# Will this change to a Trainium2 kernel pass its check?

The kernel runs 3 model parts in a row (wan, longf, mobilellm) on the 8 cores of one Trainium2 chip. It is written with Tile and Bass and kept as a source tree under src/, which a build step joins into one file. The check builds it, runs it in the instruction-level simulator with the race detector on, and compares the outputs with a reference. The source before the change passes.

## The change

~~~diff
--- a/src/schedule.py
+++ b/src/schedule.py
@@ -14,7 +14,7 @@
 from src.wan import weights as w_weights
 from src.wan.tokens import own, rows_of
 FIRST, LAST = w_plan.STAGES[0], m_plan.STAGES[-1]
-GROUPS_OF_LOADS = ("load_a", "load_c0", *(f"load_x{i}" for i in range(4)), "load_b", "load_c", "load_d", "load_e", "load_f", "load_g", "load_h", "load_i", "load_j", "load_k", "load_l")
+GROUPS_OF_LOADS = ("load_a", "load_c0", "load_x0", "load_x1", "load_b", "load_c", "load_d", "load_e", "load_f", "load_g", "load_h", "load_i", "load_j", "load_k", "load_l")
 def begin(kit):
     sync, act = (kit.nc.sync, kit.pid_sp), (kit.nc.scalar, kit.pid_act)
     with section(kit, "loads") as s:
@@ -23,7 +23,6 @@
         s.prefetch(1, kit.nc.sync)
         mod.load_vectors(kit, s, kit.nc.sync)
         norm.load(kit, s, 0, act, sync)
-        norm.load(kit, s, 1, act, sync)
         consts.load_halves(kit, s, kit.nc.sync)
 def late_loads(kit):
     with section(kit, "late loads") as s:
--- a/src/wan/attention.py
+++ b/src/wan/attention.py
@@ -4,7 +4,7 @@
 from src.common.lines import section
 from src.wan import config as C, memkv, mod
 HEAT = ((6, 4), (7, 4), (6, 3))
-REFILL = (1, "w_co3")
+REFILL = (1, "w_co0")
 def unit(kit, s, n):
     sb, (h, i) = kit.sb, divmod(n, C.TILES)
     o = kit.bank(6 + n % 2)[:, 0:128]
--- a/src/wan/memkv.py
+++ b/src/wan/memkv.py
@@ -2,7 +2,7 @@
 from src.wan import config as C
 from src.wan.bias import bias_row
 def feature_major(kit):
-    return kit.sb["x_tile0"][:].rearrange("p (k f) -> p k f", f=128)
+    return kit.sb["x_half0"][:, 0, :].rearrange("p (k f) -> p k f", f=128)
 def project(kit, s, name, psum):
     mem_t = feature_major(kit)
     bias_row(kit, psum, f"b_{name}")
@@ -25,7 +25,7 @@
         s.act.did(nc.scalar.activation(feature_major(kit)[:, 4 * q:4 * q + 4, :], kit.bank16(4 + q)[:, 0:512].rearrange("p (a b) -> p a b", a=4), ACT.Copy))
         s.touch(s.act, 4 + q)
     s.finish(s.pe, sb["mem"], sb["ident"])
-    s.finish(s.act, sb["x_tile0"])
+    s.finish(s.act, sb["x_half0"])
 def keys(kit, s, psum):
     nc, sb = kit.nc, kit.sb
     project(kit, s, "ck", psum)
--- a/src/wan/norm.py
+++ b/src/wan/norm.py
@@ -5,15 +5,15 @@
 from src.common.warm import warm
 from src.wan import bias, config as C, mod
 from src.wan.tokens import half
-def load(kit, s, i, *queues):
-    x = kit.sb[f"x_tile{i}"]
+def load(kit, s, piece, *queues):
+    x = kit.sb[f"x_half{piece}"]
     for j, (engine, pid) in enumerate(queues):
-        s.load(f"load_x{i}", x, half(x[:].unsqueeze(1), kit.ins["wan_x"], pid % 2, i, 1)[j::len(queues)], engine)
+        s.load(f"load_x{piece}", x, half(x, kit.ins["wan_x"], pid % 2, 2 * piece, 2)[j::len(queues)], engine)
 def load_rope(kit, s, engine, pid):
     for name in ("cos", "sin"):
         s.load("load_d", kit.sb[name], half(kit.sb[name], kit.ins[f"wan_{name}"], pid % 2, 0, 4), engine)
 def tile(kit, i):
-    return kit.sb[f"x_tile{i}"][:]
+    return kit.sb[f"x_half{i // 2}"][:, i % 2, :]
 class Measure:
     def __init__(self, kit, s):
         self.kit, self.s, self.roots = kit, s, {}
@@ -29,6 +29,8 @@
     def divide(self, i):
         self.s.dve.after(self.s.act, self.roots[i])
         normalize(self.s, tile(self.kit, i), tile(self.kit, i), self.st[i][:, 18:19], self.st[i][:, 20:21])
+        if i % 2:
+            self.s.finish(self.s.dve, self.kit.sb[f"x_half{i // 2}"])
 def measure(kit):
     nc, sb = kit.nc, kit.sb
     with mod.spread_first(kit):
@@ -36,13 +38,12 @@
             x = Measure(kit, s)
             mod.condition(kit, s)
             nc.scalar.preload_act_table_set(EXP_SET)
-            mod.vectors(kit, s)
             rows = mod.first(kit, s)
             s.sp.after(s.act, rows)
-            for i in (2, 3):
-                load(kit, s, i, (nc.sync, kit.pid_sp), (nc.scalar, kit.pid_act))
+            load(kit, s, 1, (nc.sync, kit.pid_sp), (nc.scalar, kit.pid_act))
+            s.prefetch(2)
             bias.load(kit, s)
-            s.prefetch(2)
+            mod.vectors(kit, s)
             for i in range(2):
                 x.root(i, x.look(i))
             for i in range(2):
@@ -52,7 +53,7 @@
             s.load("load_b", sb["mem"], [(sb["mem"][:], kit.ins["wan_mem"][:, :])])
             consts.load_pick(kit, s, nc.sync, kit.pid_sp)
             stats = [sb[f"ln_stat{i}"] for i in range(2)]
-            s.finish(s.dve, *stats, *(sb[f"x_tile{i}"] for i in range(2)))
+            s.finish(s.dve, *stats)
             s.finish(s.act, *stats, sb["eps6"])
 class Turned:
     def __init__(self, kit, s):
@@ -60,11 +61,11 @@
     def begin(self):
         kit, s = self.kit, self.s
         warm(kit, s, 0, 9)
+        ready = mod.apply_first(kit, s, kit.bank(1)[:, 0:24])
         for a in range(2):
             for k in range(C.KT):
                 self.turn(0, k, (a,))
-        ready = mod.apply_first(kit, s, kit.bank(1)[:, 0:24])
-        s.refill(s.act, ready, "w_o4")
+        s.refill(s.act, ready, "w_o0")
         return ready
     def bank(self, b, k):
         return 4 + k % 4 if b else 2 + k // 2
@@ -81,7 +82,7 @@
     def modulate(self, b, k, line):
         nc, sb, p = self.kit.nc, self.kit.sb, self.psum(b, k)
         scale, shift, out = sb["mod"][:, 12 + k:13 + k], sb["mod"][:, k:k + 1], sb[f"h_t{b}"][:, k, :]
-        line.after(self.s.pe, self.turned[b, k])
+        line.after(self.s.pe, self.turned[b, k if b else k | 1])
         if line is self.s.dve:
             n = line.did(nc.vector.tensor_scalar(out=out, in0=p, scalar1=scale, scalar2=shift, op0=ALU.mult, op1=ALU.add))
         else:
@@ -93,8 +94,8 @@
     def finish(self):
         s, sb = self.s, self.kit.sb
         stats = [sb[f"ln_stat{i}"] for i in (2, 3)]
-        s.finish(s.pe, *(sb[f"x_tile{i}"] for i in range(C.TILES)), sb["ident"], sb["ident_f"], sb["halves"], sb["mod_a_rows"], sb["heat"])
-        s.finish(s.dve, sb["mod"], sb["h_t0"], sb["h_t1"], *(sb[f"x_tile{i}"] for i in (2, 3)), *stats)
+        s.finish(s.pe, sb["x_half0"], sb["x_half1"], sb["ident"], sb["ident_f"], sb["halves"], sb["mod_a_rows"], sb["heat"])
+        s.finish(s.dve, sb["mod"], sb["h_t0"], sb["h_t1"], *stats)
         s.finish(s.act, sb["mod"], sb["h_t0"], sb["h_t1"], *stats, sb["eps6"])
 def rope_tables(kit, s):
     nc, sb = kit.nc, kit.sb
--- a/src/wan/output.py
+++ b/src/wan/output.py
@@ -16,11 +16,12 @@
     left = act.n
     s.claim(dve, sb["x1"], sb["x1_b"], sb["q2"], *(sb[f"q2_t{c}"] for c in range(3)))
     s.claim(act, *(sb[f"x1_t{c}"] for c in range(3)), sb["cq"], sb["p2"], sb["p2_t"])
-    w.all(2, 8)
+    w.all(2, 9)
+    arrived = pe.did(w.last)
     dve.after(act, gated)
-    ends = [w.end(i, 8) for i in range(len(PARTS))]
+    ends = [w.end(i, 9) for i in range(len(PARTS))]
     w.drop(hold=True)
-    s.refill(pe, ends[0])
+    s.refill(pe, arrived)
     ready = []
     for i, end in enumerate(ends):
         cols = w.columns(i)
--- a/src/wan/plan.py
+++ b/src/wan/plan.py
@@ -14,7 +14,7 @@
     ("brow", [128, D], BF, "w_attn", "w_cq"), ("brow_g", [128, 768], BF, "w_mod", "w_qkv"),
     ("g_q", [128, G], BF, "w_mod", "w_qkv"), ("g_k", [128, G], BF, "w_mod", "w_qkv"), ("g_ck", [128, G], BF, "w_mod", "w_qkv"),
     ("g_cq", [128, D], BF, "w_attn", "w_cq"),
-    *((f"x_tile{i}", [128, D], BF, "w_mod", "w_q" if i else "w_qkv") for i in range(TILES)), *((f"ln_stat{i}", [128, 21], F32, "w_mod", "w_q") for i in range(TILES)), *((f"h_t{b}", [128, KT, 256], BF, "w_q", "w_qkv") for b in range(2)),
+    *((f"x_half{j}", [128, 2, D], BF, "w_mod", "w_q" if j else "w_qkv") for j in range(2)), *((f"ln_stat{i}", [128, 21], F32, "w_mod", "w_q") for i in range(TILES)), *((f"h_t{b}", [128, KT, 256], BF, "w_q", "w_qkv") for b in range(2)),
     ("cos", [128, TILES, 64], BF, "w_mod", "w_q"), ("sin", [128, TILES, 64], BF, "w_mod", "w_q"),
     ("cos2", [128, TILES, 64, 2], BF, "w_q", "w_qkv"), ("sin2", [128, TILES, 64, 2], BF, "w_q", "w_qkv"),
     ("raw", [128, 2, G], BF, "w_q", "w_qkv"), ("rope_a", [128, 2, G], BF, "w_q", "w_qkv"), ("rope_b", [128, 2, G], BF, "w_q", "w_qkv"),
--- a/src/wan/qkv.py
+++ b/src/wan/qkv.py
@@ -61,16 +61,15 @@
             pe, act, dve = s.pe, s.act, s.dve
             tables = norm.rope_tables(kit, s)
             s.claim(s.pool, sb["sum_k_row"])
-            x.root(2, x.look(2))
-            ready, seen = tiles.begin(), x.look(3)
+            ready = tiles.begin()
             act.after(act, ready)
             for k in range(BY_ACT):
                 tiles.modulate(0, k, act)
-                if k == 2:
-                    x.root(3, seen)
             dve.after(act, ready)
             for k in range(BY_ACT, C.KT):
                 tiles.modulate(0, k, dve)
+            for i in (2, 3):
+                x.root(i, x.look(i))
             for i in (2, 3):
                 x.divide(i)
             divided = dve.n
@@ -128,7 +127,7 @@
             rotated_all(kit, s, "g_q")
             s.finish(act, sb["v_own"], sb["rstd"], sb["eps6"])
             s.finish(dve, sb["rstd"], sb["diag_k"], sb["ident"])
-            s.finish(pe, sb["x_tile0"], sb["sum_k_rows"], sb["pick_k"], kit.ps[3])
+            s.finish(pe, sb["x_half0"], sb["sum_k_rows"], sb["pick_k"], kit.ps[3])
 def diagonal(kit, s, out, column):
     return s.dve.did(kit.nc.vector.tensor_scalar(out=out, in0=kit.sb["ident"][:], scalar1=column, scalar2=None, op0=ALU.mult))
 def feature_major(kit, s, which, name, banks, diag, ready=(), free=()):
@@ -184,5 +183,5 @@
             s.touch(act, 7)
             s.finish(act, sb["memkv"], sb["eps6"], rstd)
             s.finish(dve, sb["diag_q"], sb["diag_m"], rstd)
-            s.finish(pe, sb["h_t0"], sb["h_t1"], sb["ones_sq"], sb["brow_g"], sb["x_tile0"], sb["rot"], sb["sum_rows"], sb["pick"], sb["ident"], sb["mk"], sb["diag_k"], sb["diag_q"], sb["diag_m"], *kit.ps)
+            s.finish(pe, sb["h_t0"], sb["h_t1"], sb["ones_sq"], sb["brow_g"], sb["x_half0"], sb["rot"], sb["sum_rows"], sb["pick"], sb["ident"], sb["mk"], sb["diag_k"], sb["diag_q"], sb["diag_m"], *kit.ps)
 
--- a/src/wan/wide.py
+++ b/src/wan/wide.py
@@ -19,7 +19,7 @@
     def all(self, lo, hi):
         for j in range(lo, hi):
             for i in range(len(self.parts)):
-                self.step(i, j)
+                self.last = self.step(i, j)
     def end(self, i, first):
         for j in range(first, C.KT):
             last = self.step(i, j)
~~~

## Review

The change merges four x tiles into two halves, moves refills and reorders the measure section. Which lines of src/wan/norm.py set the order of loads, statistics, division and transposes before the change?

~~~text
$ cat -n src/wan/norm.py | sed -n '1,80p'
1	from src.common import consts
2	from src.common.base import ACT, ALU, EXP_SET
3	from src.common.lines import section
4	from src.common.norms import moments, normalize, rsqrt, stats
5	from src.common.warm import warm
6	from src.wan import bias, config as C, mod
7	from src.wan.tokens import half
8	def load(kit, s, i, *queues):
9	    x = kit.sb[f"x_tile{i}"]
10	    for j, (engine, pid) in enumerate(queues):
11	        s.load(f"load_x{i}", x, half(x[:].unsqueeze(1), kit.ins["wan_x"], pid % 2, i, 1)[j::len(queues)], engine)
12	def load_rope(kit, s, engine, pid):
13	    for name in ("cos", "sin"):
14	        s.load("load_d", kit.sb[name], half(kit.sb[name], kit.ins[f"wan_{name}"], pid % 2, 0, 4), engine)
15	def tile(kit, i):
16	    return kit.sb[f"x_tile{i}"][:]
17	class Measure:
18	    def __init__(self, kit, s):
19	        self.kit, self.s, self.roots = kit, s, {}
20	        self.st = [kit.sb[f"ln_stat{i}"][:] for i in range(C.TILES)]
21	    def look(self, i):
22	        for c in range(3):
23	            stats(self.s, tile(self.kit, i), self.st[i], c, 3)
24	        self.seen = moments(self.s, self.st[i], 3)
25	        return self.seen
26	    def root(self, i, seen):
27	        self.s.act.after(self.s.dve, seen)
28	        self.roots[i] = rsqrt(self.s, self.st[i][:, 20:21], self.st[i][:, 19:20], "eps6")
29	    def divide(self, i):
30	        self.s.dve.after(self.s.act, self.roots[i])
31	        normalize(self.s, tile(self.kit, i), tile(self.kit, i), self.st[i][:, 18:19], self.st[i][:, 20:21])
32	def measure(kit):
33	    nc, sb = kit.nc, kit.sb
34	    with mod.spread_first(kit):
35	        with section(kit, "wan modulation a, norm") as s:
36	            x = Measure(kit, s)
37	            mod.condition(kit, s)
38	            nc.scalar.preload_act_table_set(EXP_SET)
39	            mod.vectors(kit, s)
40	            rows = mod.first(kit, s)
41	            s.sp.after(s.act, rows)
42	            for i in (2, 3):
43	                load(kit, s, i, (nc.sync, kit.pid_sp), (nc.scalar, kit.pid_act))
44	            bias.load(kit, s)
45	            s.prefetch(2)
46	            for i in range(2):
47	                x.root(i, x.look(i))
48	            for i in range(2):
49	                x.divide(i)
50	            bias.load_gains(kit, s)
51	            load_rope(kit, s, nc.sync, kit.pid_sp)
52	            s.load("load_b", sb["mem"], [(sb["mem"][:], kit.ins["wan_mem"][:, :])])
53	            consts.load_pick(kit, s, nc.sync, kit.pid_sp)
54	            stats = [sb[f"ln_stat{i}"] for i in range(2)]
55	            s.finish(s.dve, *stats, *(sb[f"x_tile{i}"] for i in range(2)))
56	            s.finish(s.act, *stats, sb["eps6"])
57	class Turned:
58	    def __init__(self, kit, s):
59	        self.kit, self.s, self.turned, self.emptied, self.free = kit, s, {}, {}, {}
60	    def begin(self):
61	        kit, s = self.kit, self.s
62	        warm(kit, s, 0, 9)
63	        for a in range(2):
64	            for k in range(C.KT):
65	                self.turn(0, k, (a,))
66	        ready = mod.apply_first(kit, s, kit.bank(1)[:, 0:24])
67	        s.refill(s.act, ready, "w_o4")
68	        return ready
69	    def bank(self, b, k):
70	        return 4 + k % 4 if b else 2 + k // 2
71	    def psum(self, b, k):
72	        at = 0 if b else 256 * (k % 2)
73	        return self.kit.bank16(self.bank(b, k))[:, at:at + 256]
74	    def turn(self, b, k, tiles=range(2)):
75	        kit, pe = self.kit, self.s.pe
76	        if self.bank(b, k) in self.free:
77	            pe.after(*self.free[self.bank(b, k)])
78	        for a in tiles:
79	            last = kit.nc.tensor.transpose(self.psum(b, k)[:, a * 128:(a + 1) * 128], tile(kit, 2 * b + a)[:, k * 128:(k + 1) * 128], kit.sb["ident"][:])
80	        self.turned[b, k] = pe.did(last)
~~~

The change touches many modules at once. Which files does the source tree hold, so that the section helper and refill logic can be located?

~~~text
$ wc -l src/*
     1 src/NAME
   206 src/build.py
    58 src/common/arena.py
   163 src/common/attend.py
    30 src/common/base.py
    39 src/common/consts.py
    97 src/common/exchange.py
    87 src/common/lines.py
    17 src/common/norms.py
    55 src/common/stream.py
     3 src/common/warm.py
     7 src/landing.py
    39 src/longf/attend.py
     6 src/longf/config.py
   136 src/longf/down.py
    86 src/longf/enter.py
    28 src/longf/norm.py
    81 src/longf/output.py
    15 src/longf/plan.py
    70 src/longf/project.py
    21 src/longf/up.py
    15 src/longf/weights.py
     7 src/main.py
    51 src/mobilellm/attend.py
     4 src/mobilellm/config.py
    54 src/mobilellm/down.py
    41 src/mobilellm/enter.py
    39 src/mobilellm/hidden.py
    51 src/mobilellm/output.py
    24 src/mobilellm/plan.py
    91 src/mobilellm/project.py
    51 src/mobilellm/up.py
    30 src/mobilellm/weights.py
    98 src/schedule.py
    35 src/wan/attention.py
    24 src/wan/bias.py
    13 src/wan/config.py
   123 src/wan/cross.py
    63 src/wan/cross_output.py
    62 src/wan/down.py
    52 src/wan/memkv.py
   124 src/wan/mod.py
   105 src/wan/norm.py
    58 src/wan/output.py
    40 src/wan/plan.py
   187 src/wan/qkv.py
    57 src/wan/query.py
    20 src/wan/tokens.py
    51 src/wan/up.py
    27 src/wan/weights.py
    37 src/wan/wide.py
  2879 total
~~~

Lines 36 to 56 of src/wan/norm.py gave the old order: vectors, first, two loads, prefetch, then look, root and divide. How does the section helper order claims, finishes, loads and refills?

~~~text
$ cat -n src/common/lines.py | sed -n '1,80p'
1	from contextlib import contextmanager
2	class Line:
3	    def __init__(self, engine, sem):
4	        self.engine, self.sem, self.n = engine, sem, 0
5	    def did(self, inst, by=1):
6	        inst.then_inc(self.sem, by)
7	        self.n += by
8	        return self.n
9	    def after(self, line, n=None):
10	        self.engine.wait_ge(line.sem, line.n if n is None else n)
11	class Section:
12	    def __init__(self, kit):
13	        nc, sem = kit.nc, kit.sems
14	        self.kit, self.done, self.loaded, self.read, self.groups, self.touched, self.recent = kit, {}, {}, {}, {}, {}, []
15	        self.pe, self.dve, self.act = Line(nc.tensor, sem["pe"]), Line(nc.vector, sem["dve"]), Line(nc.scalar, sem["act"])
16	        self.pool, self.sp = Line(nc.gpsimd, sem["pool"]), Line(nc.sync, sem["sp"])
17	    def finish(self, line, *tensors, n=None):
18	        self.done.setdefault((line.sem, line.n if n is None else n), []).extend(t[:] for t in tensors)
19	    def claim(self, line, *tensors):
20	        line.engine.clobber_nop([line.engine.lower_ap(t[:]) for t in tensors])
21	    def touch(self, line, *banks):
22	        for bank in banks:
23	            self.touched[line.sem, bank // 2] = line.n
24	    def load(self, group, tensor, parts, engine=None, reads=()):
25	        engine = engine or self.kit.nc.sync
26	        sem = self.kit.sems[group]
27	        entry = self.groups.setdefault(group, [sem, 0, []])
28	        for dst, src in parts:
29	            engine.dma_start(out=dst, in_=src).then_inc(sem, 16)
30	            entry[1] += 16
31	        entry[2] += [tensor, *reads]
32	    def arrived(self, line, group):
33	        line.engine.wait_ge(*self.groups[group][:2])
34	    def weights(self, name, line=None):
35	        stream = self.kit.stream
36	        slot = stream.slot(name)
37	        if slot in self.loaded:
38	            (line or self.pe).engine.wait_ge(stream.sems[slot], self.loaded[slot])
39	        return stream.get(name)
40	    def drop(self, name, line=None, n=None, hold=False):
41	        stream, line = self.kit.stream, line or self.pe
42	        self.read[stream.slot(name)] = (line, line.n if n is None else n)
43	        stream.release(name)
44	        if not hold:
45	            self.refill()
46	    def release(self, name):
47	        self.kit.stream.release(name)
48	    def refill(self, line=None, n=None, upto=None, pace=None):
49	        stream = self.kit.stream
50	        if line:
51	            self.sp.after(line, n)
52	        while (slot := stream.free(upto)) is not None:
53	            if slot in self.read:
54	                self.sp.after(*self.read[slot])
55	            if pace and len(self.recent) >= pace:
56	                self.sp.engine.wait_ge(*self.recent[-pace])
57	            self.loaded[slot] = stream.issue(self.loaded.get(slot, 0))
58	            self.recent.append((stream.sems[slot], self.loaded[slot]))
59	    def prefetch(self, count, engine=None):
60	        stream = self.kit.stream
61	        for _ in range(count):
62	            slot = stream.free(None)
63	            self.loaded[slot] = stream.issue(engine=engine)
64	    def keep(self, *names, line=None):
65	        stream, line = self.kit.stream, line or self.pe
66	        for name in names:
67	            self.read[stream.slot(name)] = (line, line.n)
68	    def close(self):
69	        stream = self.kit.stream
70	        for slot, (line, n) in self.read.items():
71	            if slot not in self.loaded:
72	                self.finish(line, stream.slots[slot], n=n)
73	        for (sem, pair), n in self.touched.items():
74	            self.done.setdefault((sem, n), []).append(self.kit.ps[pair][:])
75	        for line in (self.pe, self.dve, self.act, self.pool, self.sp):
76	            if line.n:
77	                self.done.setdefault((line.sem, line.n), [])
78	        for sem, n, tensors in self.groups.values():
79	            self.done.setdefault((sem, n), []).extend(t[:] for t in tensors)
80	        for slot, n in self.loaded.items():
~~~

The file list named src/common/stream.py and the change edits refill arguments in three files. How does this file choose, order and count the weight loads, and what guards a reused slot?

~~~text
$ cat -n src/common/stream.py | sed -n '1,55p'
1	from src.common.arena import RING_SLOTS, SLOT_BYTES
2	PIECE, WHOLE = 512, None
3	LONG = 1537
4	class Load:
5	    def __init__(self, name, shape, parts, piece=PIECE):
6	        size = 2
7	        for d in shape:
8	            size *= d
9	        assert size <= SLOT_BYTES, (name, size)
10	        self.name, self.shape, self.parts, self.piece = name, shape, parts, piece
11	def pieces(dst, src, piece):
12	    n = dst.shape[-1]
13	    parts = -(-n // (piece or n))
14	    if parts == 1 or n % parts or n >= LONG:
15	        return [(dst, src)]
16	    size = n // parts
17	    at = (slice(None),) * (len(dst.shape) - 1)
18	    return [(dst[(*at, slice(i * size, (i + 1) * size))], src[(*at, slice(i * size, (i + 1) * size))]) for i in range(parts)]
19	def block(name, src, shape, piece=PIECE):
20	    return Load(name, shape, lambda view: [(view, src)], piece)
21	class Stream:
22	    def __init__(self, kit, loads):
23	        self.nc, self.slots, self.loads = kit.nc, kit.sb.ring, loads
24	        self.at = {load.name: i for i, load in enumerate(loads)}
25	        assert len(self.at) == len(loads)
26	        self.issued, self.released = 0, 0
27	        self.sems = [kit.tc.alloc_semaphore(f"slot{i}") for i in range(RING_SLOTS)]
28	    def view(self, i):
29	        load = self.loads[i]
30	        n = 1
31	        for d in load.shape:
32	            n *= d
33	        flat = self.slots[i % RING_SLOTS][:, 0:n]
34	        dims = " ".join(f"d{j}" for j in range(len(load.shape)))
35	        return flat.rearrange(f"p ({dims}) -> p {dims}", **{f"d{j}": d for j, d in enumerate(load.shape)})
36	    def issue(self, count=0, engine=None):
37	        i = self.issued
38	        load = self.loads[i]
39	        for dst, src in (piece for pair in load.parts(self.view(i)) for piece in pieces(*pair, load.piece)):
40	            (engine or self.nc.sync).dma_start(out=dst, in_=src).then_inc(self.sems[i % RING_SLOTS], 16)
41	            count += 16
42	        self.issued += 1
43	        return count
44	    def slot(self, name):
45	        return self.at[name] % RING_SLOTS
46	    def free(self, upto):
47	        ready = self.issued < min(self.at[upto] if upto else len(self.loads), self.released + RING_SLOTS)
48	        return self.issued % RING_SLOTS if ready else None
49	    def release(self, name):
50	        assert self.at[name] == self.released, (name, self.loads[self.released].name)
51	        self.released += 1
52	    def get(self, name):
53	        i = self.at[name]
54	        assert self.released <= i < self.issued, (name, i, self.released, self.issued)
55	        return self.view(i)
~~~

The loading limits w_o0 and w_co0 refer to positions in the weight stream. What is the order and size of the wan weights, and where do w_o, w_cq and w_co lie?

~~~text
$ cat -n src/wan/weights.py | sed -n '1,27p'
1	from src.common.base import ds
2	from src.common.stream import WHOLE, Load, block
3	from src.wan.config import D, G, HALF, UP_BLOCKS
4	def loads(kit):
5	    ins, out = kit.ins, []
6	    rows = lambda src, k, n: src[k * 128:(k + n) * 128].rearrange("(k p) c -> p k c", p=128)
7	    def grouped(name):
8	        w = ins[f"wan_w_{name}"]
9	        return [block(f"w_{name}{i}", rows(w, 6 * i, 6), (6, G)) for i in range(2)]
10	    w_mod = ins["wan_w_mod"]
11	    first = [block(f"w_mod_a{i}", rows(w_mod[:, ds(pid % 2 * D + HALF * i, HALF)], 0, 3), (3, HALF), WHOLE) for i, pid in enumerate((kit.pid_act, kit.pid_sp))]
12	    rest = [block(f"w_mod_b{k}", rows(w_mod[:, ds(kit.pid_sp % 2 * (2 * D) + 3072, 2 * D)], k, 1), (1, 2 * D)) for k in range(3)]
13	    out += first + grouped("k") + grouped("ck") + grouped("q") + grouped("v") + grouped("cv") + rest
14	    w_o = ins["wan_w_o"][:, :].rearrange("(g h p) c -> p g h c", h=3, p=128)
15	    out += [block(f"w_o{i}", w_o[:, i % 2 * 2:i % 2 * 2 + 2, i // 2, :], (2, D)) for i in range(6)]
16	    for name in ("cq", "co"):
17	        out += [block(f"w_{name}{i}", rows(ins[f"wan_w_{name}"], 2 * i, 2), (2, D), WHOLE) for i in range(6)]
18	    for b, (c, n) in enumerate(UP_BLOCKS):
19	        out += [block(f"w_up{b}_{i}", rows(ins["wan_w_up"], 6 * i, 6)[:, :, c:c + n], (6, n)) for i in range(2)]
20	    w = ins["wan_w_down"]
21	    for half in range(2):
22	        cols = slice(half * HALF, (half + 1) * HALF)
23	        out += [block(f"w_down{half}_{i}", rows(w, 4 * i, 4)[:, :, cols], (4, HALF), WHOLE) for i in range(4)]
24	        last = lambda view, cols=cols: [(view[:, 0, :], w[2048:2176, cols]), (view[64:128, 1, :], w[2176:2240, cols])]
25	        out.append(Load(f"w_down{half}_4", (2, HALF), last))
26	    assert all(isinstance(x, Load) for x in out)
27	    return out
~~~

The change makes the refill of src/wan/output.py wait for an earlier count. Which claims, drops, reads and waits surround that refill?

~~~text
$ cat -n src/wan/output.py | sed -n '1,58p'
1	from src.common.base import ACT, ALU
2	from src.wan import config as C, mod
3	from src.wan.wide import Wide, blocks, cut, turn
4	ORDER = [3 * g + h for h in range(3) for g in range(4)]
5	PARTS = ((5, 0, 512), (6, 512, 512), (7, 1024, 256), (4, 1280, 256))
6	TURNS = (3, 5, 6)
7	def block(kit, k):
8	    return kit.sb[f"mix_all{k % 3}"][:, 2 * (k // 3):2 * (k // 3) + 2, :]
9	def run(kit, s, queries):
10	    nc, sb, (pe, dve, act) = kit.nc, kit.sb, (s.pe, s.dve, s.act)
11	    summed = mod.sums(kit, s)
12	    w = Wide(kit, s, "o", PARTS, ORDER, lambda k: block(kit, k))
13	    w.bias()
14	    w.all(0, 2)
15	    gated = mod.gates(kit, s, summed)
16	    left = act.n
17	    s.claim(dve, sb["x1"], sb["x1_b"], sb["q2"], *(sb[f"q2_t{c}"] for c in range(3)))
18	    s.claim(act, *(sb[f"x1_t{c}"] for c in range(3)), sb["cq"], sb["p2"], sb["p2_t"])
19	    w.all(2, 8)
20	    dve.after(act, gated)
21	    ends = [w.end(i, 8) for i in range(len(PARTS))]
22	    w.drop(hold=True)
23	    s.refill(pe, ends[0])
24	    ready = []
25	    for i, end in enumerate(ends):
26	        cols = w.columns(i)
27	        dve.after(pe, end)
28	        dve.did(nc.vector.tensor_tensor(out=sb["x1"][:, cols], in0=w.psum(i), in1=sb["gate2"][:, cols], op=ALU.mult))
29	        s.touch(dve, PARTS[i][0])
30	        dve.after(dve)
31	        ready.append(dve.did(nc.vector.tensor_tensor(out=sb["x1_b"][:, cols], in0=sb["x1"][:, cols], in1=sb["x_own"][:, cols], op=ALU.add)))
32	    turned = {}
33	    def turned_part(c, k, count, part, last):
34	        p = kit.bank16(TURNS[c])
35	        pe.after(dve, ready[part])
36	        n = turn(kit, s, k, sb["x1_b"], p[:, 128 * (k % 4):], count)
37	        if last:
38	            act.after(pe, n)
39	            turned[c] = act.did(nc.scalar.activation(sb[f"x1_t{c}"][:], blocks(p), ACT.Copy))
40	            s.touch(act, TURNS[c])
41	    pe.after(act, left)
42	    turned_part(0, 0, 4, 0, True)
43	    queries.bias()
44	    turned_part(1, 4, 4, 1, True)
45	    pe.after(act, turned[0])
46	    queries.all(0, 2)
47	    turned_part(2, 8, 2, 2, False)
48	    turned_part(2, 10, 2, 3, True)
49	    dve.after(dve)
50	    for c in range(3):
51	        dve.did(nc.vector.tensor_tensor(out=sb["x1"][:, cut(c)], in0=sb["x1"][:, cut(c)], in1=sb["x_own"][:, cut(c)], op=ALU.add))
52	    dve.after(dve)
53	    for c in range(3):
54	        dve.did(nc.vector.tensor_tensor(out=sb["x1"][:, cut(c)], in0=sb["x1"][:, cut(c)], in1=sb["b_co"][:, cut(c)], op=ALU.add))
55	    s.finish(dve, sb["x1"], sb["x_own"], sb["gate2"], sb["b_co"])
56	    s.finish(pe, *(sb[f"mix_all{h}"] for h in range(3)), sb["x1_b"])
57	    s.finish(act, *(sb[f"x1_t{c}"] for c in range(3)))
58	    return turned
~~~

The output section waits on each read slot again in lines 53 to 54 of src/common/lines.py, so its earlier refill likely holds. src/wan/norm.py is unread after line 80, and the change waits on turned[0, k | 1] there. How do modulate, free and the finish of Turned use the banks and counts?

~~~text
$ cat -n src/wan/norm.py | sed -n '80,105p'
80	        self.turned[b, k] = pe.did(last)
81	    def modulate(self, b, k, line):
82	        nc, sb, p = self.kit.nc, self.kit.sb, self.psum(b, k)
83	        scale, shift, out = sb["mod"][:, 12 + k:13 + k], sb["mod"][:, k:k + 1], sb[f"h_t{b}"][:, k, :]
84	        line.after(self.s.pe, self.turned[b, k])
85	        if line is self.s.dve:
86	            n = line.did(nc.vector.tensor_scalar(out=out, in0=p, scalar1=scale, scalar2=shift, op0=ALU.mult, op1=ALU.add))
87	        else:
88	            n = line.did(nc.scalar.activation(out, p, ACT.Identity, scale=scale, bias=shift))
89	        self.emptied[b, k] = self.free[self.bank(b, k)] = (line, n)
90	        self.s.touch(line, self.bank(b, k))
91	    def need(self, b, k):
92	        self.s.pe.after(*self.emptied[b, k])
93	    def finish(self):
94	        s, sb = self.s, self.kit.sb
95	        stats = [sb[f"ln_stat{i}"] for i in (2, 3)]
96	        s.finish(s.pe, *(sb[f"x_tile{i}"] for i in range(C.TILES)), sb["ident"], sb["ident_f"], sb["halves"], sb["mod_a_rows"], sb["heat"])
97	        s.finish(s.dve, sb["mod"], sb["h_t0"], sb["h_t1"], *(sb[f"x_tile{i}"] for i in (2, 3)), *stats)
98	        s.finish(s.act, sb["mod"], sb["h_t0"], sb["h_t1"], *stats, sb["eps6"])
99	def rope_tables(kit, s):
100	    nc, sb = kit.nc, kit.sb
101	    for a in range(2):
102	        s.pool.did(nc.gpsimd.tensor_copy(sb["cos2"][:, :, :, a], sb["cos"][:]))
103	        s.pool.did(nc.gpsimd.tensor_scalar(out=sb["sin2"][:, :, :, a], in0=sb["sin"][:], scalar1=-1.0 if a == 0 else 1.0, scalar2=None, op0=ALU.mult))
104	    s.finish(s.pool, sb["cos"], sb["sin"])
105	    return s.pool.n
~~~

The change shows the front of the keys section in src/wan/qkv.py. What follows there, and which waits stand before memkv overwrites the feature-major tile?

~~~text
$ cat -n src/wan/qkv.py | sed -n '77,156p'
77	            def other(j):
78	                if j == 0:
79	                    pe.after(dve, divided)
80	                tiles.turn(1, j)
81	                tiles.modulate(1, j, act if j % 5 in (0, 2) else dve)
82	            def second(j):
83	                if j >= C.KT - AHEAD:
84	                    other(j - C.KT + AHEAD)
85	            def third(j):
86	                if j + AHEAD < C.KT:
87	                    other(j + AHEAD)
88	                tiles.need(1, j)
89	            ends = [
90	                project(kit, s, "k", 0, at[0], FIRST, lambda j: tiles.need(0, FIRST[j])),
91	                project(kit, s, "k", 1, at[1], step=second), project(kit, s, "k", 2, at[2], step=third),
92	            ]
93	            tiles.finish()
94	            dve.after(s.pool, tables)
95	            for i in range(3):
96	                rotate(kit, s, KEYS, i, at[i], "g_k", ends[i])
97	            rotate(kit, s, KEYS, 3, at[3], "g_k", project(kit, s, "k", 3, at[3]))
98	            memkv.turn_memory(kit, s, lambda: sums_out(kit, s, 0, sb["sum_k_row"], kit.bank(7)))
99	            s.touch(act, 7)
100	            rotated_all(kit, s, "g_k")
101	def queries(kit):
102	    nc, sb = kit.nc, kit.sb
103	    with gather(kit, [(sb["sum_rows"][:], sb["sum_row"][:])], "R p f -> S (R p) f"):
104	        with section(kit, "wan queries") as s:
105	            pe, act, dve, at = s.pe, s.act, s.dve, [kit.bank(i)[:, 0:C.G] for i in range(C.TILES)]
106	            s.claim(s.pool, sb["sum_row"])
107	            for i in range(C.TILES):
108	                n = project(kit, s, "q", i, at[i])
109	                if i == C.TILES - 1:
110	                    psum = kit.bank(6)[:, 0:4]
111	                    act.after(pe, pe.did(nc.tensor.matmul(psum, lhsT=sb["sum_k_rows"][:], rhs=sb["pick_k"][:], start=True, stop=True)))
112	                    dve.after(act, rsqrt(s, sb["rstd"][:, 0:4], psum, "eps6", 1.0 / C.D))
113	                    s.touch(act, 6)
114	                    for j in range(C.TILES):
115	                        diagonal(kit, s, sb["diag_k"][:, j, :], sb["rstd"][:, j:j + 1])
116	                rotate(kit, s, QUERIES, i, at[i], "g_q", n)
117	                if i == 0:
118	                    memkv.keys(kit, s, kit.bank(7)[:, 0:C.G])
119	            def out(j):
120	                if j == 6:
121	                    sums_out(kit, s, 4, sb["sum_row"], kit.bank(5))
122	                    s.touch(act, 5)
123	            p = kit.bank(4)[:, 0:C.G]
124	            act.after(pe, project(kit, s, "v", 0, p, step=out))
125	            act.did(nc.scalar.activation(sb["v_own"][:, 0, :], p, ACT.Copy))
126	            s.touch(act, 4)
127	            s.keep("w_v0", "w_v1")
128	            rotated_all(kit, s, "g_q")
129	            s.finish(act, sb["v_own"], sb["rstd"], sb["eps6"])
130	            s.finish(dve, sb["rstd"], sb["diag_k"], sb["ident"])
131	            s.finish(pe, sb["x_tile0"], sb["sum_k_rows"], sb["pick_k"], kit.ps[3])
132	def diagonal(kit, s, out, column):
133	    return s.dve.did(kit.nc.vector.tensor_scalar(out=out, in0=kit.sb["ident"][:], scalar1=column, scalar2=None, op0=ALU.mult))
134	def feature_major(kit, s, which, name, banks, diag, ready=(), free=()):
135	    nc, sb, (pe, dve, act) = kit.nc, kit.sb, (s.pe, s.dve, s.act)
136	    for h in range(C.HEADS):
137	        p = kit.bank(banks[h])
138	        if h < len(free) and free[h]:
139	            pe.after(*free[h])
140	        for i in range(C.TILES):
141	            if h == 0 and ready:
142	                pe.after(dve, ready[i])
143	            last = nc.tensor.matmul(p[:, i * 128:(i + 1) * 128], lhsT=sb["rot"][:, which, i, h * 128:(h + 1) * 128], rhs=diag[:, i, :], start=True, stop=True)
144	        line = dve if h == 1 else act
145	        line.after(pe, pe.did(last))
146	        out = sb[f"{name}{h}"]
147	        line.did(nc.scalar.activation(out[:], p, ACT.Copy) if line is act else nc.vector.tensor_copy(out[:], p))
148	        s.touch(line, banks[h])
149	        s.finish(line, out)
150	def values(kit):
151	    nc, sb = kit.nc, kit.sb
152	    with swap(kit, [*((sb[f"k_oth{h}"][:], sb[f"k_own{h}"][:]) for h in range(C.HEADS)), (sb["v_oth"][:], sb["v_own"][:])]):
153	        with section(kit, "wan values") as s:
154	            pe, dve, act, free, rstd = s.pe, s.dve, s.act, {}, sb["rstd"]
155	            s.claim(s.pool, *(sb[f"k_own{h}"] for h in range(C.HEADS)), sb["v_own"])
156	            s.claim(dve, sb["k_own1"])
~~~

The feature-major memory now lies in x_half0[:, 0, :]. Which engine writes and reads it in src/wan/memkv.py, and after which counts?

~~~text
$ cat -n src/wan/memkv.py | sed -n '1,52p'
1	from src.common.base import ACT, ALU
2	from src.wan import config as C
3	from src.wan.bias import bias_row
4	def feature_major(kit):
5	    return kit.sb["x_tile0"][:].rearrange("p (k f) -> p k f", f=128)
6	def project(kit, s, name, psum):
7	    mem_t = feature_major(kit)
8	    bias_row(kit, psum, f"b_{name}")
9	    for i in range(2):
10	        w = s.weights(f"w_{name}{i}")
11	        for k in range(6):
12	            last = kit.nc.tensor.matmul(psum, lhsT=mem_t[:, 6 * i + k, :], rhs=w[:, k, :], start=False, stop=i == 1 and k == 5)
13	        s.pe.did(last)
14	        s.drop(f"w_{name}{i}", hold=True)
15	def turn_memory(kit, s, between):
16	    nc, sb, ends = kit.nc, kit.sb, []
17	    for q in range(3):
18	        for j in range(4):
19	            k = 4 * q + j
20	            last = nc.tensor.transpose(kit.bank16(4 + q)[:, j * 128:(j + 1) * 128], sb["mem"][:, k * 128:(k + 1) * 128], sb["ident"][:])
21	        ends.append(s.pe.did(last))
22	    between()
23	    for q in range(3):
24	        s.act.after(s.pe, ends[q])
25	        s.act.did(nc.scalar.activation(feature_major(kit)[:, 4 * q:4 * q + 4, :], kit.bank16(4 + q)[:, 0:512].rearrange("p (a b) -> p a b", a=4), ACT.Copy))
26	        s.touch(s.act, 4 + q)
27	    s.finish(s.pe, sb["mem"], sb["ident"])
28	    s.finish(s.act, sb["x_tile0"])
29	def keys(kit, s, psum):
30	    nc, sb = kit.nc, kit.sb
31	    project(kit, s, "ck", psum)
32	    s.act.after(s.pe)
33	    s.act.after(s.act)
34	    n = s.act.did(nc.scalar.activation(sb["square"][:, 0:C.G], psum, ACT.Square, accum_out=sb["ssq"][:, 8:9]))
35	    s.finish(s.act, sb["square"], sb["ssq"], kit.ps[3])
36	    s.dve.after(s.act, n)
37	    s.dve.did(nc.vector.tensor_tensor(out=sb["mk"][:], in0=psum, in1=sb["g_ck"][:], op=ALU.mult))
38	    s.finish(s.dve, sb["mk"], sb["g_ck"], kit.ps[3])
39	def values(kit, s, psum):
40	    project(kit, s, "cv", psum)
41	    s.act.after(s.pe)
42	    return s.act.did(kit.nc.scalar.activation(kit.sb["memkv"][:, 3:6, :], psum.rearrange("p (a b) -> p a b", a=3), ACT.Copy))
43	def turn(kit, s, psum, diag):
44	    nc, sb = kit.nc, kit.sb
45	    for h in range(3):
46	        last = nc.tensor.matmul(psum[:, h * 128:(h + 1) * 128], lhsT=sb["mk"][:, h * 128:(h + 1) * 128], rhs=diag, start=True, stop=True)
47	    s.pe.did(last)
48	    s.act.after(s.pe)
49	    return s.act.did(nc.scalar.activation(sb["memkv"][:, 0:3, :], psum.rearrange("p (a b) -> p a b", a=3), ACT.Copy))
50	def shared(kit):
51	    flat = lambda x, dims: x[:].rearrange(f"{dims} a f -> {dims} (a f)")
52	    return flat(kit.sb["memkv_all"], "p r"), flat(kit.sb["memkv"], "p"), "repeat", "R p f -> S p R f"
~~~

src/wan/output.py showed run receiving queries from a caller. How does src/wan/cross.py start the section, and does it refill, keep or drop other slots?

~~~text
$ cat -n src/wan/cross.py | sed -n '60,123p'
60	        self.turned[g] = pe.did(last)
61	        act.after(pe, first)
62	        a = act.did(act.engine.activation(out[:, 0:4, :], blocks(t[:, 0:512]), ACT.Copy))
63	        dve.after(pe, self.turned[g])
64	        self.s.touch(act, 2)
65	        self.emptied[g] = (a, dve.did(dve.engine.tensor_copy(out[:, 4:8, :], blocks(t[:, 512:1024]))))
66	        self.s.touch(dve, 2)
67	    def values(self, g):
68	        pe, dve, sb = self.s.pe, self.s.dve, self.kit.sb
69	        o = self.kit.bank((4, 6, 5)[g])
70	        pe.after(self.s.act, self.exped[min(g, 1)])
71	        pe.after(self.s.act, self.emptied[g][0])
72	        for j in range(4):
73	            h = 4 * g + j
74	            if j == 2:
75	                pe.after(dve, self.emptied[g][1])
76	            for t in range(2):
77	                last = pe.engine.matmul(o[:, j * 128:(j + 1) * 128], lhsT=sb["memkv_all"][:, 2 * (h // 3) + t, 3 + h % 3, :], rhs=sb["p2_t"][:, 2 * h + t, :], start=t == 0, stop=t == 1)
78	        dve.after(pe, pe.did(last))
79	        self.mixed[g] = dve.did(dve.engine.tensor_copy(sb[f"cmix{g}"][:], blocks(o)))
80	        self.s.touch(dve, (4, 6, 5)[g])
81	        self.s.finish(dve, sb[f"cmix{g}"])
82	def run(kit):
83	    sb = kit.sb
84	    with section(kit, "wan output and cross-attention") as s:
85	        x, w = Cross(kit, s), query.sums(kit, s)
86	        scored = query.project(kit, s, x, w, output.run(kit, s, w))
87	        co = sums(kit, s)
88	        warm(kit, s, 2, 6)
89	        x.exp(0, *x.topped[:2])
90	        ready = x.diagonals(0)
91	        x.top(2, scored)
92	        s.dve.after(s.dve)
93	        x.topped.append(x.scale(2))
94	        x.exp(1, x.topped[2])
95	        x.turn(0, ready)
96	        warm(kit, s, 5, 4)
97	        x.exp(2, x.topped[3])
98	        ready = x.diagonals(1)
99	        x.values(0)
100	        x.turn(1, ready)
101	        s.pe.after(s.dve, x.mixed[0])
102	        s.pe.after(s.act, x.exped[1])
103	        for j in range(3):
104	            co.step(0, j)
105	        ready = x.diagonals(2)
106	        x.values(1)
107	        s.pe.after(s.act, x.exped[2])
108	        co.step(0, 3)
109	        co.step(1, 0)
110	        co.step(2, 0)
111	        x.turn(2, ready)
112	        co.step(1, 1)
113	        co.step(2, 1)
114	        x.values(2)
115	        s.keep("w_co0", "w_co1")
116	        s.finish(s.dve, sb["stat"], sb["diag4"], sb["cq"])
117	        s.finish(s.act, sb["p2"], sb["p2_t"])
118	        s.finish(s.pe, sb["memkv_all"], sb["p2"], sb["p2_t"], sb["heat"], *(sb[f"q2_t{c}"] for c in range(3)), *(sb[f"cmix{c}"] for c in range(3)), *kit.ps)
119	        s.finish(s.dve, sb["p2_t"], sb["ident"], *(sb[f"q2_t{c}"] for c in range(3)))
120	CO = ((7, 0, 512), (0, 512, 512), (1, 1024, 256), (6, 1280, 256))
121	BEGUN = (4, 2, 2, 0)
122	def sums(kit, s, opened=False):
123	    return Wide(kit, s, "co", CO, list(range(C.KT)), lambda k: kit.sb[f"cmix{k // 4}"][:, k % 4, :], opened)
~~~

The w_co0 kept by src/wan/cross.py line 115 is now loaded in that same section, so line 71 of src/common/lines.py skips its read count. The reuse of the ring continues into src/wan/cross_output.py. Does that section read w_co0 and w_co1 again on the tensor engine before their slots are dropped and refilled?

~~~text
$ cat -n src/wan/cross_output.py | sed -n '1,63p'
1	from src.common.base import ACT, ALU
2	from src.common.exchange import swap
3	from src.common.lines import section
4	from src.common.norms import moments, normalize, rsqrt, stats
5	from src.common.warm import warm
6	from src.wan import config as C, cross
7	from src.wan.wide import cut
8	EMPTIER = ("act", "act", "act", "dve", "dve", "dve", "act", "dve", "act", "dve", "act", "dve")
9	BANKS = (3, 4, 5, 2)
10	def matmuls(kit, s):
11	    w = cross.sums(kit, s, True)
12	    for i, begun in enumerate(cross.BEGUN):
13	        w.opened = begun > 0
14	        for j in range(begun, 6):
15	            w.step(i, j)
16	    ends = [w.end(i, 6) for i in range(len(cross.CO))]
17	    w.drop(True)
18	    return w, ends
19	def run(kit):
20	    nc, sb = kit.nc, kit.sb
21	    with swap(kit, [(sb[f"h2_oth{c}"][:], sb[f"h2{c}"][:]) for c in range(3)]):
22	        with section(kit, "wan cross output") as s:
23	            pe, dve, act = s.pe, s.dve, s.act
24	            s.claim(s.pool, *(sb[f"h2{c}"] for c in range(3)))
25	            s.claim(dve, sb["x2"], sb["x2_h"], sb["stat"], *(sb[f"h2{c}"] for c in range(3)))
26	            s.claim(act, *(sb[f"h2{c}"] for c in range(3)))
27	            w, ends = matmuls(kit, s)
28	            warm(kit, s, 2, 8)
29	            st, x2 = sb["stat"], sb["x2"][:]
30	            for i, end in enumerate(ends):
31	                cols = w.columns(i)
32	                dve.after(pe, end)
33	                dve.did(nc.vector.tensor_tensor(out=sb["x2"][:, cols], in0=w.psum(i), in1=sb["x1"][:, cols], op=ALU.add))
34	                s.touch(dve, cross.CO[i][0])
35	                dve.after(dve)
36	                for c in range(cols.start // 256, cols.stop // 256):
37	                    stats(s, x2, st, c, 6)
38	            moments(s, st, 6)
39	            act.after(dve)
40	            rsqrt(s, st[:, 38:39], st[:, 37:38], "eps6")
41	            dve.after(act)
42	            ready = [normalize(s, sb["x2_h"][:, cut(c)], sb["x2"][:, cut(c)], st[:, 36:37], st[:, 38:39]) for c in range(3)]
43	            emptied = {}
44	            for k in range(C.KT):
45	                if k % 4 == 0:
46	                    pe.after(dve, ready[k // 4])
47	                bank = BANKS[k % 4]
48	                p = kit.bank16(bank)[:, 0:128]
49	                if k >= 4:
50	                    pe.after(*emptied[k - 4])
51	                line = getattr(s, EMPTIER[k])
52	                line.after(pe, pe.did(nc.tensor.transpose(p, sb["x2_h"][:, k * 128:(k + 1) * 128], sb["ident"][:])))
53	                scale, shift, out = sb["mod"][:, 48 + k:49 + k], sb["mod"][:, 36 + k:37 + k], sb[f"h2{k // 4}"][:, k % 4, :]
54	                if line is act:
55	                    n = act.did(nc.scalar.activation(out, p, ACT.Identity, scale=scale, bias=shift))
56	                else:
57	                    n = dve.did(nc.vector.tensor_scalar(out=out, in0=p, scalar1=scale, scalar2=shift, op0=ALU.mult, op1=ALU.add))
58	                emptied[k] = (line, n)
59	                s.touch(line, bank)
60	                s.finish(line, sb[f"h2{k // 4}"])
61	            s.finish(dve, sb["x2"], sb["x1"], sb["x2_h"], sb["stat"], sb["mod"])
62	            s.finish(act, sb["eps6"])
63	            s.finish(pe, *(sb[f"cmix{c}"] for c in range(3)), sb["x2_h"], sb["ident"], sb["heat"], *kit.ps)
~~~

In src/wan/cross_output.py lines 13 to 15 only the last part of CO, for which BEGUN is 0, still reads w_co0; line 17 drops it whole. The values section of src/wan/qkv.py was read only to line 156. Which refill, drops and waits follow there, now that w_o0 to w_o3 are first loaded from it?

~~~text
$ cat -n src/wan/qkv.py | sed -n '156,187p'
156	            s.claim(dve, sb["k_own1"])
157	            s.claim(act, sb["k_own0"], sb["k_own2"])
158	            feature_major(kit, s, KEYS, "k_own", (6, 7, 0), sb["diag_k"])
159	            s.claim(dve, sb["diag_q"], sb["diag_m"], sb["q_t1"])
160	            s.claim(act, sb["q_t0"], sb["q_t2"])
161	            for i in range(1, C.TILES):
162	                p = kit.bank(4 + i % 2)[:, 0:C.G]
163	                if i == 3:
164	                    pe.after(act, free[1])
165	                act.after(pe, project(kit, s, "v", i, p))
166	                if i == 1:
167	                    s.refill(pe, upto="w_cq1")
168	                free[i] = act.did(nc.scalar.activation(sb["v_own"][:, i, :], p, ACT.Copy))
169	                s.touch(act, 4 + i % 2)
170	            s.finish(act, sb["v_own"])
171	            psum = kit.bank(1)[:, 0:5]
172	            act.after(pe, pe.did(nc.tensor.matmul(psum, lhsT=sb["sum_rows"][:], rhs=sb["pick"][:], start=True, stop=True)))
173	            dve.after(act, rsqrt(s, rstd[:, 4:9], psum, "eps6", 1.0 / C.D))
174	            s.touch(act, 1)
175	            dve.did(nc.vector.tensor_scalar(out=rstd[:, 4:8], in0=rstd[:, 4:8], scalar1=C.SCALE, scalar2=None, op0=ALU.mult))
176	            dve.after(dve)
177	            ready = [diagonal(kit, s, sb["diag_q"][:, i, :], rstd[:, 4 + i:5 + i]) for i in range(C.TILES)]
178	            last = diagonal(kit, s, sb["diag_m"][:], rstd[:, 8:9])
179	            memkv.values(kit, s, kit.bank(6)[:, 0:C.G])
180	            s.touch(act, 6)
181	            feature_major(kit, s, QUERIES, "q_t", (3, 4, 5), sb["diag_q"], ready, (None, (act, free[2]), (act, free[3])))
182	            pe.after(dve, last)
183	            memkv.turn(kit, s, kit.bank(7)[:, 0:C.G], sb["diag_m"][:])
184	            s.touch(act, 7)
185	            s.finish(act, sb["memkv"], sb["eps6"], rstd)
186	            s.finish(dve, sb["diag_q"], sb["diag_m"], rstd)
187	            s.finish(pe, sb["h_t0"], sb["h_t1"], sb["ones_sq"], sb["brow_g"], sb["x_tile0"], sb["rot"], sb["sum_rows"], sb["pick"], sb["ident"], sb["mk"], sb["diag_k"], sb["diag_q"], sb["diag_m"], *kit.ps)
~~~

No hazard was seen to fire; arena fit and src/common/attend.py stay unread. What does the check of the changed kernel give?

## Verdict

1. The change merges x tiles into halves, moves statistics, vectors and transposes, and moves refill limits.
2. Halves: divide finishes each half on dve; norm.finish covers pe. The act write of memkv.py line 25 waits for transposes that follow those of x_half0 on pe.
3. The statistics of tiles 2 and 3 now follow the modulations of b equal to 0. In keys, root waits for moments and divide waits for root, so reads precede the overwrite; qkv.py line 79 still holds pe. The modulations of b equal to 0 do not wait for these statistics, and those of b equal to 1 come after the division, so no cycle appears.
4. For b equal to 0, the wait k | 1 is a later count in the same bank when k is even, and the same count when k is odd.
5. Refills: w_o0 is position 15, and qkv.py line 167 loads the rest below w_cq1. In output.py, slots read in the section still wait through lines.py lines 53 to 54; the others likely rest on done lists.
6. The heaviest race risk is w_co0: loaded in the section, its keep at cross.py line 115 is skipped by lines.py line 71. cross_output.py reads and drops it on pe, which lists a later count.
7. Open: arena placement of the larger halves was not computed, and the unread code of attend.py; a fit and no conflict are likely.

Forecast: passes.

## The check

~~~text
tile_stack_wan_longf_mobilellm.py: 49 modules, 2723 lines
Relative error of output 0 in the simulator: 2.555e-03
Relative error of output 1 in the simulator: 5.175e-03
Relative error of output 2 in the simulator: 6.220e-03
1 passed
~~~

## What the pass rests on

The changed kernel passed. The mod copy now goes ahead of the transposes, so the wait in Turned.modulate likely carries them alone. Which library lines raise RaceCondition or an uninitialized read?

~~~text
$ grep -rnE 'RaceCondition|uninitialized|potentially conflicting|same bank|bank.*(conflict|collision|race)' lib/concourse
(library or docs, not printed)
~~~

Does any page say whether the race detector compares PSUM accesses by bytes or by bank, for the choice between k and k | 1?

~~~text
$ grep -rnE '[Rr]ace detector|RaceCondition|same PSUM bank|one PSUM bank|same bank' docs
(library or docs, not printed)
~~~

docs/trainium-docs/memories/02-psum.md says the detector compares PSUM accesses of two engines per bank and quadrant, whatever the bytes. The library stubs name PsumBankConflict as a kind of RaceCondition. With k instead of k | 1 restored in Turned.modulate, does the check find the open transpose of the odd block?

For b equal to 0, Turned.bank puts blocks k and k + 1 of an even k in one PSUM bank. Begin now issues apply_first before the transposes, so waiting for ready no longer covers them. The index k | 1 makes the reader wait for the last of the bank's four transposes, two tiles for each of two blocks. With plain k, act may read block 0 in bank 2 while pe writes block 1 there. The bytes differ, but the bank is the same, so the race detector should report a PSUM bank conflict in the keys section, although the values would likely be right.

~~~diff
--- a/src/wan/norm.py
+++ b/src/wan/norm.py
@@ -82,7 +82,7 @@
     def modulate(self, b, k, line):
         nc, sb, p = self.kit.nc, self.kit.sb, self.psum(b, k)
         scale, shift, out = sb["mod"][:, 12 + k:13 + k], sb["mod"][:, k:k + 1], sb[f"h_t{b}"][:, k, :]
-        line.after(self.s.pe, self.turned[b, k if b else k | 1])
+        line.after(self.s.pe, self.turned[b, k])
         if line is self.s.dve:
             n = line.did(nc.vector.tensor_scalar(out=out, in0=p, scalar1=scale, scalar2=shift, op0=ALU.mult, op1=ALU.add))
         else:
~~~

Likely a data race: the kernel should build, then the race detector should raise PsumBankConflict in the run, between a transpose of pe and the Identity activation of act on bank 2, in the keys section.

~~~text
tile_stack_wan_longf_mobilellm.py: 49 modules, 2723 lines
E   concourse.bass_interp.WorkerRaceCondition: Worker process crashed during simulation: 1 (exit code 1), 2 (exit code 1), 3 (exit code 1), 4 (exit code 1), 5 (exit code 1), 6 (exit code 1), 7 (exit code 1), 8 (exit code 1)
E   Worker 1 raised bass_rust.PsumBankConflict: PSUM bank conflict (core 0): Activation READ(ps1) and the earlier PE WRITE(ps1) both use PSUM bank 2, partitions 0-31, and nothing orders them: the earlier instruction is PE instruction #66 and engine Activation is only synchronized with PE instructions through #65. Two engines may not access one 2048-byte PSUM bank within the same 32-partition quadrant at the same time, reads included and whether or not their bytes overlap (here partitions 0-127 on PE and 0-127 on Activation): the bank is one single-ported RAM per partition and the hardware does not arbitrate. On trn2 the NEFF runs to completion and NRT reports TRAINIUM_NC_ERROR_TYPE_PSUM_COLLISION (NRT_EXEC_COMPLETED_WITH_ERR, code 1004), a colliding read can return corrupted data and a colliding Activation or DVE write is mostly dropped; measured for every pairing of a PE write, an Activation read or write and a DVE read or write in one block, clean across quadrants and across banks. Order the two with a semaphore wait, or put them on different banks. (neuron-cc's scheduler fences su
E   Prior Instruction I-532 :  PE Matmult out=[dt.bfloat16@ps1_set+384:[[2048, 128], [1, 128]]] in=[dt.bfloat16@timed_kernel/ident_142_set:[[128, 128], [1, 128]], dt.bfloat16@timed_kernel/x_half0_158_set+1664:[[3072, 128], [1, 128]]] start_tensor_calc=True stop_tensor_calc=True is_transpose=True tile_size=(128, 128) tile_position=(0, 0)  update:S[pe]++1 layer=timed_kernel
E   Current Instruction I-557 : ACT Activation wait:S[pe]>=4 out=[dt.bfloat16@timed_kernel/h_t0_168_set:[[3072, 128], [1, 256]]] in=[dt.bfloat16@ps1_set:[[2048, 128], [1, 256]], dt.float32@timed_kernel/mod_215_set:[[72, 128], [1, 1]], dt.float32@timed_kernel/mod_215_set+12:[[72, 128], [1, 1]], 0] func=ActivationFunctionType.Identity  update:S[act]++1 layer=timed_kernel
E   Prior WRITE AP: PhysicalAccessPattern(ap=[[2048, 128], [1, 128]], offset=384, dtype=dt.bfloat16, dynamic_ap_info=None, memref='ps1', memsetref='ps1_set', shape_register=None, bass_ap=None)
E   Current READ AP: PhysicalAccessPattern(ap=[[2048, 128], [1, 256]], offset=0, dtype=dt.bfloat16, dynamic_ap_info=None, memref='ps1', memsetref='ps1_set', shape_register=None, bass_ap=None)
E   Prior Instruction Traceback:
E     File "test_sim_stack_wan_longf_mobilellm.py", line 1161, in test_tile_stack_wan_longf_mobilellm
E       _rtest()
E     File "test_sim_stack_wan_longf_mobilellm.py", line 867, in test_tile_stack_wan_longf_mobilellm
E       _ret = tile_stack_wan_longf_mobilellm_kernel(tc, ins, outs)
E     File "src/main.py:7, in tile_stack_wan_longf_mobilellm_kernel
E       schedule__run(tc, ins, outs)
E     File "src/schedule.py:95, in schedule__run
E       schedule__wan_layer(kit, y0)
E     File "src/schedule.py:36, in schedule__wan_layer
E       wan_qkv__keys(kit)
E     File "src/wan/qkv.py:64, in wan_qkv__keys
E       ready = tiles.begin()
E     File "src/wan/norm.py:67, in begin
E       self.turn(0, k, (a,))
E     File "src/wan/norm.py:80, in turn
E       last = kit.nc.tensor.transpose(self.psum(b, k)[:, a * 128:(a + 1) * 128], wan_norm__tile(kit, 2 * b + a)[:, k * 128:(k + 1) * 128], kit.sb["ident"][:])
E   Current Instruction Traceback:
E     File "test_sim_stack_wan_longf_mobilellm.py", line 1161, in test_tile_stack_wan_longf_mobilellm
E       _rtest()
E     File "test_sim_stack_wan_longf_mobilellm.py", line 867, in test_tile_stack_wan_longf_mobilellm
E       _ret = tile_stack_wan_longf_mobilellm_kernel(tc, ins, outs)
E     File "src/main.py:7, in tile_stack_wan_longf_mobilellm_kernel
E       schedule__run(tc, ins, outs)
E     File "src/schedule.py:95, in schedule__run
E       schedule__wan_layer(kit, y0)
E     File "src/schedule.py:36, in schedule__wan_layer
E       wan_qkv__keys(kit)
E     File "src/wan/qkv.py:67, in wan_qkv__keys
E       tiles.modulate(0, k, act)
E     File "src/wan/norm.py:89, in modulate
E       n = line.did(nc.scalar.activation(out, p, common_base__ACT.Identity, scale=scale, bias=shift))
E   (The other workers' errors are in this exception's `raised`, and on stderr.)
1 failed
~~~

## Why

In the changed src/wan/norm.py, Turned.begin issues mod.apply_first before the transposes, so the count ready no longer covers them. For b equal to 0, Turned.bank puts blocks k and k + 1 of an even k in one PSUM bank, and modulate waits on semaphore pe for turned[0, k | 1], the last transpose into that bank. With plain k, the run raised PsumBankConflict: the activation on bank 2 was synchronized with pe only through #65, while transpose #66 wrote there. The changed kernel passed; the runs do not isolate the merged halves, the moved statistics or the refill limits. In these runs, a modulation with b equal to 0 was refused when the last transpose into its bank was unordered with it, and held when turned[0, k | 1] covered that transpose.

Read before the verdict: src/wan/norm.py:1-80, src/common/lines.py:1-80, src/common/stream.py:1-55, src/wan/weights.py:1-27, src/wan/output.py:1-58, src/wan/norm.py:80-105, src/wan/qkv.py:77-156, src/wan/memkv.py:1-52, src/wan/cross.py:60-123, src/wan/cross_output.py:1-63, src/wan/qkv.py:156-187.
